# Will this change to a Trainium2 kernel pass its check?

The kernel runs 3 model parts in a row (dcn, ernie, nllbd) on the 8 cores of one Trainium2 chip. It is written with Tile and Bass and kept as a source tree under src/, which a build step joins into one file. The check builds it, runs it in the instruction-level simulator with the race detector on, and compares the outputs with a reference. The source before the change passes.

## The change

~~~diff
--- a/src/common/exchange.py
+++ b/src/common/exchange.py
@@ -31,6 +31,11 @@
         each = ENGINES // len(pairs)
         plan = lambda rank: [(rank ^ 1, dst, src, each) for dst, src in pairs]
         self._full(plan, [d for d, _ in pairs], late)
+    def die(self, landing, source, late=3000):
+        slot = self.free.pop(0)
+        plan = lambda rank: [(rank ^ q, landing[:, q - 1], source(q), 5) for q in (1, 2, 3)]
+        self._send(slot, plan)
+        self.c.wait_inc(slot, 15, acquire=[landing], expected_ns=late)
     def gather_half(self, dst, src, late=3000):
         plan = lambda rank: [(2 * p + rank % 2, dst(rank // 2), src, 4) for p in range(4)]
         self._full(plan, [dst(p) for p in range(4)], late)
--- a/src/common/norms.py
+++ b/src/common/norms.py
@@ -3,6 +3,7 @@
 ACT = mybir.ActivationFunctionType
 TABLES = "natural_log_exp_and_others"
 def rstd(k, out, var, eps, scale=1.0):
+    k.nc.scalar.preload_act_table_set(TABLES)
     k.nc.scalar.activation(out, var, ACT.Ln, bias=k.eps[eps][: out.shape[0], :], scale=scale)
     k.nc.scalar.activation(out, out, ACT.Exp, scale=-0.5)
 def column_sums(k, bank, parts, width):
--- a/src/common/softmax.py
+++ b/src/common/softmax.py
@@ -2,7 +2,7 @@
 ALU = mybir.AluOpType
 ACT = mybir.ActivationFunctionType
 AX = mybir.AxisListType
-def rows(k, scores, out, cols, parts, scale, scaler=None):
+def rows(k, scores, out, cols, parts, scale):
     nc, n = k.nc, len(scores)
     top, total, inv = (cols[:, i : i + 1] for i in range(3))
     for i, s in enumerate(scores):
@@ -16,5 +16,5 @@
         nc.vector.tensor_tensor(total, parts[:, 1, 0:1], parts[:, 1, 1:2], op=ALU.add)
     nc.vector.reciprocal(inv, total if n > 1 else parts[:, 1, 0:1])
     for o in out:
-        (scaler or nc.vector).tensor_scalar(o, o, inv, None, op0=ALU.mult)
+        nc.vector.tensor_scalar(o, o, inv, None, op0=ALU.mult)
 
--- a/src/common/stream.py
+++ b/src/common/stream.py
@@ -1,13 +1,15 @@
+import math
 from concourse import mybir
 from src.common.spmd import span
-SLOT = 8 * 1024
+SLOT = 4 * 1024
 def fetch(tc, engine, sem, moves, tiles):
     with tc.tile_critical(done={(sem, 16 * len(moves)): tiles}):
         for dst, src in moves:
             engine.dma_start(out=dst, in_=src).then_inc(sem, 16)
 class Load:
-    def __init__(self, name, shape, parts, slots=1):
-        self.name, self.shape, self.parts, self.slots = name, shape, parts, slots
+    def __init__(self, name, shape, parts):
+        self.name, self.shape, self.parts = name, shape, parts
+        self.slots = -(-2 * math.prod(shape) // SLOT)
 class Stream:
     def __init__(self, tc, pool, base, slots, engine):
         self.tc, self.pool, self.base, self.n, self.engine = tc, pool, base, slots, engine
--- a/src/dcn/out.py
+++ b/src/dcn/out.py
@@ -10,10 +10,11 @@
         t = k.new(f"dcn.out{i}")
         k.nc.scalar.copy(t[:], pt[:n].rearrange("p m f -> p (m f)"))
         tiles.append(t)
+        yield 0.8
     def pieces(rank):
         cols = slice(rank % 2 * c.HALF, (rank % 2 + 1) * c.HALF)
         return [
             (c.rows_of(k.y0, tile, cols), t[:], share) for t, tile, share in zip(tiles, c.row_tiles(rank // 2), (4, 6, 6))
         ]
-    return k.exchange.to_rank0(pieces)
+    k.done0 = k.exchange.to_rank0(pieces)
 
--- a/src/dcn/plan.py
+++ b/src/dcn/plan.py
@@ -31,9 +31,9 @@
     ("dcn.small", (128, 3, c.ROWS), F32, "dcn.d3", "dcn.d3"),
     ("dcn.yo", BLOCK, BF16, "dcn.d3", "late.mlp"),
     ("dcn.yp", (128, c.KT, 2 * c.NEXT), BF16, "dcn.load", "ernie.qkv"),
-    ("dcn.out0", (c.LEAD, c.HALF), BF16, "early.mlp", "early.mlp"),
-    ("dcn.out1", (c.NEXT, c.HALF), BF16, "early.mlp", "early.mlp"),
-    ("dcn.out2", (c.NEXT, c.HALF), BF16, "early.mlp", "early.mlp"),
+    ("dcn.out0", (c.LEAD, c.HALF), BF16, "late.attn", "late.attn"),
+    ("dcn.out1", (c.NEXT, c.HALF), BF16, "late.attn", "late.attn"),
+    ("dcn.out2", (c.NEXT, c.HALF), BF16, "late.attn", "late.attn"),
 ]
 SHARED = ["dcn.x1p", "dcn.x2p", "dcn.h1p", "dcn.h2p", "dcn.stat.p", "dcn.yp"]
 def loads(ins, core):
@@ -43,6 +43,6 @@
         return Load("dcn." + n, shape, rows_own_first(core, w[n], c.HALF, full))
     def d1(i):
         return Load(f"dcn.d1.{i}", shape, rows_own_first(core, w["d1"], c.HALF, slice(i * c.HALF, (i + 1) * c.HALF)))
-    d2 = Load("dcn.d2", (4 * c.KT, c.HALF), rows_own_first(core, w["d2"], 2 * c.HALF, full), slots=2)
+    d2 = Load("dcn.d2", (4 * c.KT, c.HALF), rows_own_first(core, w["d2"], 2 * c.HALF, full))
     return [square("c0"), d1(0), square("c1"), d1(1), square("c2"), d2, square("d3")]
 
--- a/src/ernie/attention.py
+++ b/src/ernie/attention.py
@@ -44,7 +44,7 @@
     def weights(self, s, turn, ps):
         p = self.p[:, turn % 3]
         out = [p[:, 4 * i : 4 * i + x.shape[1] // 128].rearrange("p t n -> p (t n)") for i, x in enumerate(ps)]
-        softmax.rows(self.k, ps, out, self.k["ernie.st"][:, s], self.k["ernie.tops"][:, s], c.SCALE, self.k.nc.gpsimd)
+        softmax.rows(self.k, ps, out, self.k["ernie.st"][:, s], self.k["ernie.tops"][:, s], c.SCALE)
         return p
     def mix(self, s, turn, p):
         k, nc, tiles = self.k, self.k.nc, s // 2 + 1
@@ -53,11 +53,11 @@
         for t in range(tiles):
             nc.tensor.transpose(pt[:, t, :], p[:, t, :], k.ident[:])
         flipped = self.pt[:, turn % 2, :tiles]
-        (nc.scalar.copy if turn % 2 else nc.vector.tensor_copy)(flipped, pt[:, :tiles])
+        nc.scalar.copy(flipped, pt[:, :tiles])
         out = k.arena.bank(mixed[turn % len(mixed)], (128, 128), F32, name="mix")
         for t in range(tiles):
             nc.tensor.matmul(out[:], lhsT=k["ernie.v"][:, t, :], rhs=flipped[:, t, :], start=t == 0, stop=t == tiles - 1)
         at = s * c.ROWS - self.part.first
         mo = self.mo[:, :, at : at + c.ROWS]
-        (nc.vector.tensor_copy if turn % 2 else nc.scalar.copy)(mo, out[:].rearrange("p (h n) -> p h n", n=c.ROWS))
+        nc.vector.tensor_copy(mo, out[:].rearrange("p (h n) -> p h n", n=c.ROWS))
 
--- a/src/ernie/config.py
+++ b/src/ernie/config.py
@@ -10,7 +10,7 @@
 UNITS = TOK // ROWS
 KEYS = 32
 KEY_TILES = TOK // KEYS
-HIDDEN = 1536
+HIDDEN = 768
 MT = HIDDEN // 128
 SCALE = 0.088388348
 EPS = 1e-6
@@ -26,15 +26,18 @@
     def span(self):
         return slice(self.first, self.first + self.n)
     @property
+    def matmul(self):
+        return self.n / 1900 + 0.002
+    @property
     def units(self):
         return list(reversed(range(self.first // ROWS, (self.first + self.n) // ROWS)))
-EARLY = Part("early", 0, 48, 6, (48,))
-LATE = Part("late", 48, 144, 3, (72, 72))
+EARLY = Part("early", 0, 48, 3, (48,))
+LATE = Part("late", 48, 144, 1, (72, 72))
 def shards():
-    cols = (None, "hbm")
-    out = {f"ernie_w_{n}": cols for n in ("q", "k", "v", "o", "gate", "up")}
-    out["ernie_w_down"] = ("hbm", None)
-    return out
+    die = ("core_b", "hbm")
+    out = {f"ernie_w_{n}": (None, "hbm") for n in ("q", "k", "v", "o")}
+    out |= {f"ernie_w_{n}": (None, die) for n in ("gate", "up")}
+    return out | {"ernie_w_down": (die, None)}
 def rows_of(view, first, n, at):
     return view.rearrange("(n s) f -> n s f", s=STRIDE)[first : first + n, at, :].rearrange("n o f -> n (o f)")
 
--- a/src/ernie/mlp.py
+++ b/src/ernie/mlp.py
@@ -4,66 +4,44 @@
 from src.ernie import config as c
 ALU = mybir.AluOpType
 ACT = mybir.ActivationFunctionType
-class Group:
-    def __init__(self, k, part, first, banks):
-        self.k, self.part, self.first, self.banks = k, part, first, banks
-    def open(self):
-        n = self.part.group
-        self.acc = [Accumulators(self.k, [b], 512 // n, n, used=self.part.n) for b in self.banks]
-    def project(self, half):
-        k = self.k
-        gx = k[self.part.name + ".gx"][:, half * c.KT : (half + 1) * c.KT]
-        for name, acc in zip(("gate", "up"), self.acc):
-            for m in range(self.part.group):
-                chunk, column = divmod(self.first + m, 4)
-                w = k.stream.get(f"ernie.{name}.{chunk}")
-                how = dict(column=column - m, first=half == 0, last=half == 1)
-                project(k, acc, [m], [(w, half * c.KT, gx, c.KT)], **how)
-    def finish(self):
-        k, nc, part = self.k, self.k.nc, self.part
-        n, act = part.group, k[part.name + ".act"]
-        gate, value = (a.tiles[0][:, :, : part.n] for a in self.acc)
-        r = norms.over(k[part.name + ".r"][:], n)
-        g, s, u = (act[:, i] for i in range(3))
-        nc.vector.tensor_tensor(g, gate, r, op=ALU.mult)
-        nc.scalar.activation(s, g, ACT.Silu)
-        nc.vector.tensor_tensor(u, value, r, op=ALU.mult)
-        nc.vector.tensor_tensor(k[part.name + ".hid"][:, self.first : self.first + n, :], s, u, op=ALU.mult)
-def up(k, part, pairs, heads, ready):
-    for n in ("act", "hid"):
-        k.new(f"{part.name}.{n}")
-    groups = [Group(k, part, s, pairs[i % len(pairs)]) for i, s in enumerate(range(0, c.MT, part.group))]
-    cost = part.group * c.KT * 2 * (part.n / 1900 + 0.002)
-    for g in groups[:heads]:
-        g.open()
-        g.project(0)
-        yield cost
-    ready()
-    yield 0.5
-    for i, g in enumerate(groups):
-        if i >= heads:
-            g.open()
-            g.project(0)
-            yield cost
-        g.project(1)
-        g.finish()
-        yield cost
+def up(k, part, pairs):
+    name, n, width = part.name, part.group, 2 * part.n
+    hid, act, gx = k.new(name + ".hid"), k.new(name + ".act"), k[name + ".gx"][:].rearrange("p b a n -> p b (a n)")
+    weights = [k.stream.get("ernie." + w) for w in ("gate", "up")]
+    for turn, first in enumerate(range(0, c.MT, n)):
+        accs = [Accumulators(k, [b], 512 // n, n, used=width) for b in pairs[turn % len(pairs)]]
+        for acc, w in zip(accs, weights):
+            project(k, acc, range(n), [(w, 0, gx, 2 * c.KT)], column=first)
+            yield n * 2 * c.KT * 2 * part.matmul
+        gate, value = (a.tiles[0][:, :, :width] for a in accs)
+        _join(k, gate, value, norms.over(k[name + ".r"][:], n), act[:, turn % 2], hid[:, first : first + n, :])
+        yield 0.3
+def _join(k, gate, value, r, work, out):
+    g, s, u = (work[:, i] for i in range(3))
+    k.nc.vector.tensor_tensor(g, gate, r, op=ALU.mult)
+    k.nc.scalar.activation(s, g, ACT.Silu)
+    k.nc.vector.tensor_tensor(u, value, r, op=ALU.mult)
+    k.nc.vector.tensor_tensor(out, s, u, op=ALU.mult)
 def down(k, part, banks):
-    nc, name = k.nc, part.name
-    w, hid = [k.stream.get(f"ernie.down.{i}") for i in range(3)], k[name + ".hid"]
-    send, out, x = k.new(name + ".part"), k.new(name + ".yo"), k[name + ".x1"]
-    for own in (0, 1):
-        acc = Accumulators(k, banks[own], 512 // (c.KT // len(banks[own])), c.KT, used=part.n)
-        parts = [(w[i], 0, hid[:, 4 * i : 4 * i + 4, :], 4) for i in range(3)]
+    nc, name, n = k.nc, part.name, part.n
+    w, hid = k.stream.get("ernie.down"), k[name + ".hid"]
+    send, out, x, pp = k.new(name + ".part"), k.new(name + ".yo"), k[name + ".x1"], k[name + ".pp"]
+    for half in (1, 0):
+        use = banks[1 - half]
+        acc = Accumulators(k, use, 512 // (c.KT // len(use)), c.KT, used=2 * n)
         for m in range(c.KT):
-            project(k, acc, [m], parts, column=0 if own else c.KT)
-            yield c.MT * (part.n / 1900 + 0.002)
+            project(k, acc, [m], [(w, 0, hid, c.MT)], column=half * c.KT)
+            yield c.MT * 2 * part.matmul
         for m in range(c.KT):
-            if own:
-                nc.vector.tensor_tensor(x[:, m, :], acc(m), x[:, m, :], op=ALU.add)
+            both = acc(m).rearrange("p (a n) -> p a n", a=2)
+            if half:
+                nc.scalar.copy(send[:, 0:3:2, m, :], both)
             else:
-                nc.scalar.copy(send[:, m, :], acc(m))
-        if not own:
-            k.exchange.swap([(k[name + ".pp"][:], send[:])])
-    nc.vector.tensor_tensor(out[:], x[:], k[name + ".pp"][:], op=ALU.add)
+                nc.scalar.copy(send[:, 1, m, :], both[:, 1])
+                nc.vector.tensor_tensor(x[:, m, :], both[:, 0], x[:, m, :], op=ALU.add)
+    k.exchange.die(pp[:], lambda q: send[:, q - 1])
+    yield 1.0
+    nc.vector.tensor_tensor(pp[:, 0], pp[:, 0], pp[:, 1], op=ALU.add)
+    nc.vector.tensor_tensor(x[:], x[:], pp[:, 2], op=ALU.add)
+    nc.vector.tensor_tensor(out[:], x[:], pp[:, 0], op=ALU.add)
 
--- a/src/ernie/oproj.py
+++ b/src/ernie/oproj.py
@@ -7,28 +7,28 @@
     nc, name = k.nc, part.name
     w = k.stream.get("ernie.o")
     acc = Accumulators(k, banks, 512 // (c.KT // len(banks)), c.KT, used=part.n)
-    mo, mp = k[name + ".mo"], k[name + ".mp"]
-    for m in range(c.KT):
-        project(k, acc, [m], [(w, 0, mo, c.HEADS)], last=False)
-    yield c.KT * c.HEADS * (part.n / 1900 + 0.002)
-    for m in range(c.KT):
-        project(k, acc, [m], [(w, c.HEADS, mp, c.HEADS)], first=False)
-    yield c.KT * c.HEADS * (part.n / 1900 + 0.002)
+    for half, mixed in enumerate((k[name + ".mo"], k[name + ".mp"])):
+        for m in range(c.KT):
+            project(k, acc, [m], [(w, half * c.HEADS, mixed, c.HEADS)], first=half == 0, last=half == 1)
+        yield c.KT * c.HEADS * part.matmul
     x, xo = k.new(name + ".x1"), k.new(name + ".x1o")
     for m in range(c.KT):
         at = slice(64 + part.first, 64 + part.first + part.n)
         nc.vector.tensor_tensor(x[:, m, :], acc(m), k["dcn.yo"][:, m, at], op=ALU.add)
     nc.vector.tensor_copy(xo[:], x[:])
-    k.exchange.swap([(k[name + ".x1p"][:], xo[:])])
+    k.exchange.die(k[name + ".x1p"][:], lambda q: xo[:])
     k.new(name + ".gx"), k.new(name + ".sq")
     _scaled(k, part, 0, xo[:])
-def _scaled(k, part, half, x):
-    gx, sq = (k[f"{part.name}.{n}"][:, half * c.KT : (half + 1) * c.KT, :] for n in ("gx", "sq"))
+    yield 1.5
+def _scaled(k, part, q, x):
+    half, pair = q % 2, q // 2
+    gx, sq = (k[f"{part.name}.{n}"][:, half * c.KT : (half + 1) * c.KT, pair, :] for n in ("gx", "sq"))
     norms.gain_and_square(k, x, gx, sq, lambda i: k.ernie_vec.col("g_m", half * c.KT + i))
 def peer(k, part, bank):
     name = part.name
-    _scaled(k, part, 1, k[name + ".x1p"][:])
-    r = k.new(name + ".r")
-    ps = norms.column_sums(k, bank, [k[name + ".sq"][:]], part.n)
+    for q in (1, 2, 3):
+        _scaled(k, part, q, k[name + ".x1p"][:, q - 1])
+    r, sq = k.new(name + ".r"), k[name + ".sq"][:].rearrange("p b a n -> p b (a n)")
+    ps = norms.column_sums(k, bank, [sq], 2 * part.n)
     norms.rstd(k, r[:], ps[:], c.EPS, scale=1.0 / (2 * c.HALF))
 
--- a/src/ernie/plan.py
+++ b/src/ernie/plan.py
@@ -32,7 +32,7 @@
 SHARED = ["ernie.kvall"]
 def part_buffers(part):
     n, tiles, name = part.n, part.units[0] // 2 + 1, part.name
-    block, both = (128, c.KT, n), (128, 2 * c.KT, n)
+    block = (128, c.KT, n)
     attn, rest = name + ".attn", name + ".mlp"
     own = [
         ("p", (128, 3, tiles, 128), BF16, attn, attn),
@@ -40,16 +40,17 @@
         ("mo", (128, c.HEADS, n), BF16, attn, rest),
         ("x1", block, F32, rest, rest),
         ("x1o", block, BF16, rest, rest),
-        ("gx", both, BF16, rest, rest),
-        ("sq", both, BF16, rest, rest),
-        ("r", (128, n), F32, rest, rest),
-        ("act", (128, 3, part.group, n), BF16, rest, rest),
-        ("hid", (128, c.MT, n), BF16, rest, rest),
-        ("part", block, BF16, rest, rest),
+        ("gx", (128, 2 * c.KT, 2, n), BF16, rest, rest),
+        ("sq", (128, 2 * c.KT, 2, n), BF16, rest, rest),
+        ("r", (128, 2 * n), F32, rest, rest),
+        ("act", (128, 2, 3, part.group, 2 * n), BF16, rest, rest),
+        ("hid", (128, c.MT, 2 * n), BF16, rest, rest),
+        ("part", (128, 3, c.KT, n), BF16, rest, rest),
         ("yo", block, BF16, rest, rest),
         *((f"out{i}", (rows, c.HALF), BF16, rest, rest) for i, rows in enumerate(part.tiles)),
     ]
-    landing = [("mp", (128, c.HEADS, n), BF16), ("x1p", block, BF16), ("pp", block, BF16)]
+    three = (128, 3, c.KT, n)
+    landing = [("mp", (128, c.HEADS, n), BF16), ("x1p", three, BF16), ("pp", three, BF16)]
     own += [(s, shape, d, "dcn.load", rest) for s, shape, d in landing]
     return [(f"{name}.{s}", *spec) for s, *spec in own]
 BUFFERS += part_buffers(c.EARLY) + part_buffers(c.LATE)
@@ -66,16 +67,11 @@
     ]
     out = [Load("ernie.kv", (8, 2 * c.DIM), both)]
     out += [Load(f"ernie.q.{i}", (8, cut), cols("q", i)) for i in range(2)]
-    out += [Load("ernie.o", (16, cut), rows_own_first(core, w["o"], 1024, slice(0, cut)), slots=2)]
-    for i in range(c.HIDDEN // cut):
-        out += [Load(f"ernie.{n}.{i}", (8, cut), cols(n, i)) for n in ("gate", "up")]
-    own, other = core.halves(c.HALF)
-    for i in range(3):
-        rows = w["down"][i * 512 : (i + 1) * 512, :]
-        parts = [
-            (lambda t, h=h: t[:, :, h * cut : (h + 1) * cut], rows[:, span(at, cut)].rearrange("(k p) n -> p k n", p=128))
-            for h, at in enumerate((own, other))
-        ]
-        out.append(Load(f"ernie.down.{i}", (4, 2 * cut), parts))
-    return out
+    out += [Load("ernie.o", (16, cut), rows_own_first(core, w["o"], 1024, slice(0, cut)))]
+    out += [Load(f"ernie.{n}", (8, c.HIDDEN), cols(n, 0, c.HIDDEN)) for n in ("gate", "up")]
+    parts = [
+        (lambda t, h=h: t[:, :, h * cut : (h + 1) * cut], w["down"][:, span(at, cut)].rearrange("(k p) n -> p k n", p=128))
+        for h, at in enumerate(core.halves(c.HALF))
+    ]
+    return out + [Load("ernie.down", (c.MT, 2 * cut), parts)]
 
--- a/src/nllbd/layer.py
+++ b/src/nllbd/layer.py
@@ -4,6 +4,7 @@
 def run(k, banks, fill):
     attention.buffers(k)
     x0, x1, x2, out = k["nllbd.take"], k.new("nllbd.x1"), k.new("nllbd.x2"), k.new("nllbd.out")
+    fill(EXCHANGE)
     inputs.norm(k, x0, "a", banks[2:4], fill)
     attention.own(k, banks, fill)
     fill(EXCHANGE)
--- a/src/nllbd/memory.py
+++ b/src/nllbd/memory.py
@@ -14,6 +14,9 @@
         for j in range(c.MEM_TILES):
             nc.tensor.transpose(pt[:, j, :], n[:, j, i * 128 : (i + 1) * 128], k.ident[:])
         (nc.scalar.copy if i % 2 else nc.vector.tensor_copy)(t[:, i, :], pt[:].rearrange("p t n -> p (t n)"))
+        yield 0.4
     proj.heads(k, proj.small(k, "ck"), t, "b_ck", k.new("nllbd.ck")[:], banks[0])
+    yield 1.0
     proj.rows(k, proj.small(k, "cv"), t, c.MEM_TILES, "b_cv", k.new("nllbd.cv")[:], banks[1])
+    yield 1.5
 
--- a/src/nllbd/plan.py
+++ b/src/nllbd/plan.py
@@ -51,5 +51,5 @@
     def whole(name, shape):
         return Load("nllbd." + name, shape, [(lambda t: t[:], w(name))])
     small = [(lambda t, i=i: t[:, i], w(n)) for i, n in enumerate(SMALL)]
-    return [Load("nllbd.small", (8, 8, 128), small, slots=2), whole("up", (8, c.HIDDEN)), whole("down", (32, 128))]
+    return [Load("nllbd.small", (8, 8, 128), small), whole("up", (8, c.HIDDEN)), whole("down", (32, 128))]
 
--- a/src/schedule.py
+++ b/src/schedule.py
@@ -29,7 +29,7 @@
     "late.attn": {"early.attn", "early.mlp", "nllbd.mem", "nllbd.run"},
     "late.mlp": {"early.mlp", "nllbd.mem", "nllbd.run"},
 }
-RING = 15
+RING = 27
 def buffers():
     ring = [("ring", (128, RING * SLOT // 2), BF16, STAGES[0], STAGES[-1])]
     fixed = [(n, s, d, STAGES[0], STAGES[-1]) for n, s, d in consts.BUFFERS]
@@ -51,10 +51,10 @@
             k.new(name)
         shared = [k[n][:] for n in landing] + [k.y0[:, :], k.y1[:, :]]
         me = {e: Core(e) for e in (nc.sync, nc.scalar)}
-        load.fetch(k, load.tiles(k), me)
+        load.vectors(k, nc.scalar)
+        load.fetch(k, load.tiles(k), {nc.sync: me[nc.sync]})
         k.stream = Stream(tc, k.arena.sbuf_pool, k.arena.where["ring"], RING, nc.sync)
         k.stream.follow(loads(ins, me[nc.sync]))
-        load.vectors(k, nc.scalar)
         consts.build(k)
         k.exchange = stack.enter_context(Exchange(tc, sems=48, shared=shared))
         nc.scalar.preload_act_table_set(norms.TABLES)
@@ -68,16 +68,15 @@
         attention.values(k, 0)
         memory.fetch(k, k.nc.sync)
         nllbd_tables.fetch(k, k.nc.sync)
-        front(k, early)
+        rest = other_work(k, late)
+        front(k, early, lambda budget: spend(rest, budget))
         k.nllbd_vec.turn(5)
         nllbd_tables.mask(k)
-        memory.run(k, [6, 7])
-        done0 = dcn_out.send(k, [6, 7])
-        done1 = ernie_out.send(k, early)
-        rest = late_steps(k, late)
+        spend(memory.run(k, [6, 7]), 1e9)
         layer.run(k, [4, 5, 6, 7], lambda budget: spend(rest, budget))
         spend(rest, 1e9)
-        store(k, 0, [(*done0, k.y0[:, :])], k.y0[:, :])
+        done1 = k.done1
+        store(k, 0, [(*k.done0, k.y0[:, :])], k.y0[:, :])
         store(k, 1, [(*done1, k.y1[:, :]), (*k.done2, k.y1[:, :])], k.y1[:, :])
         k.exchange.finish()
 def spend(steps, budget):
@@ -103,23 +102,29 @@
     norm.finish(k)
     last.peer()
     norm.output(k, last.acc)
-def late_steps(k, part):
+def other_work(k, part):
     yield from attention.Attention(k, part, [0, 1], [2], [3]).steps()
+    yield from dcn_out.send(k, [0, 1])
     yield from oproj.run(k, part, [0, 1])
-    yield from mlp.up(k, part, [(2, 3), (0, 1)], 1, lambda: oproj.peer(k, part, 0))
-    yield from mlp.down(k, part, [[0, 1], [2, 3]])
+    oproj.peer(k, part, 2)
+    yield 1.0
+    yield from mlp.up(k, part, [(2, 3), (0, 1)])
+    yield from mlp.down(k, part, [[0, 1, 2, 3]] * 2)
     ernie_out.turn(k, part, [0, 1])
     k.done2 = ernie_out.send(k, part)
-    for name in ("ernie.o", *(f"ernie.{n}.{i}" for n in ("gate", "up", "down") for i in range(3))):
-        k.stream.release(name)
+    k.stream.release(*("ernie." + n for n in ("o", "gate", "up", "down")))
     yield 2.0
 def store(k, i, waits, gathered):
     k.exchange.on_rank0(waits, [ET.SP], lambda: k.nc.sync.dma_start(out=k.outs[i][:, :], in_=gathered))
-def front(k, part):
-    spend(attention.Attention(k, part, [0, 1], [2, 3], [4, 5]).steps(), 1e9)
-    spend(oproj.run(k, part, [6, 7]), 1e9)
-    spend(mlp.up(k, part, [(0, 1), (2, 3)], 2, lambda: oproj.peer(k, part, 4)), 1e9)
-    spend(mlp.down(k, part, [[5], [6]]), 1e9)
-    ernie_out.turn(k, part, [7])
+def front(k, part, fill):
+    spend(attention.Attention(k, part, [4, 5], [6], [7]).steps(), 1e9)
+    fill(5.0)
+    spend(oproj.run(k, part, [4]), 1e9)
+    fill(2.5)
+    oproj.peer(k, part, 5)
+    spend(mlp.up(k, part, [(6, 7), (4, 5)]), 1e9)
+    spend(mlp.down(k, part, [[6], [7]]), 1e9)
+    ernie_out.turn(k, part, [4])
     inputs.hand_over(k, k[part.name + ".out0"])
+    k.done1 = ernie_out.send(k, part)
 
~~~

## Review

The question for this read is how stages, the overlap table, the ring and the order of calls are set in src/schedule.py.

~~~text
$ cat -n src/schedule.py | sed -n '1,80p'
1	from contextlib import ExitStack
2	from concourse import mybir
3	from src.common import consts, norms
4	from src.common.arena import Arena
5	from src.common.exchange import Exchange
6	from src.common.kernel import Kernel
7	from src.common.spmd import Core
8	from src.common.stream import SLOT, Stream
9	from src.dcn import config as dcn_config
10	from src.dcn import cross, deep, load, norm
11	from src.dcn import out as dcn_out
12	from src.dcn import plan as dcn_plan
13	from src.ernie import attention, mlp, oproj, qkv
14	from src.ernie import config as ernie_config
15	from src.ernie import out as ernie_out
16	from src.ernie import plan as ernie_plan
17	from src.ernie import tables as ernie_tables
18	from src.nllbd import config as nllbd_config
19	from src.nllbd import inputs, layer, memory
20	from src.nllbd import plan as nllbd_plan
21	from src.nllbd import tables as nllbd_tables
22	BF16 = mybir.dt.bfloat16
23	ET = mybir.EngineType
24	STAGES = [
25	    *("dcn.load", "dcn.c0", "dcn.d1", "dcn.c1", "dcn.d2", "dcn.d3", "ernie.qkv"),
26	    *("early.attn", "early.mlp", "nllbd.mem", "nllbd.run", "late.attn", "late.mlp"),
27	]
28	BESIDE = {
29	    "late.attn": {"early.attn", "early.mlp", "nllbd.mem", "nllbd.run"},
30	    "late.mlp": {"early.mlp", "nllbd.mem", "nllbd.run"},
31	}
32	RING = 15
33	def buffers():
34	    ring = [("ring", (128, RING * SLOT // 2), BF16, STAGES[0], STAGES[-1])]
35	    fixed = [(n, s, d, STAGES[0], STAGES[-1]) for n, s, d in consts.BUFFERS]
36	    return ring + fixed + dcn_plan.BUFFERS + ernie_plan.BUFFERS + nllbd_plan.BUFFERS
37	def shards():
38	    return dcn_config.shards() | ernie_config.shards() | nllbd_config.shards()
39	def loads(ins, core):
40	    return dcn_plan.loads(ins, core) + ernie_plan.loads(ins, core) + nllbd_plan.loads(ins, core)
41	def run(tc, ins, outs):
42	    nc = tc.nc
43	    k = Kernel(tc, ins, outs)
44	    with ExitStack() as stack:
45	        k.arena = Arena(tc, STAGES, buffers(), BESIDE)
46	        k.arena.open(stack)
47	        k.y0 = nc.dram_tensor("y0_rank0", [1024, 1024], BF16)
48	        k.y1 = nc.dram_tensor("y1_rank0", [768, 1024], BF16)
49	        landing = dcn_plan.SHARED + ernie_plan.SHARED + nllbd_plan.SHARED
50	        for name in landing:
51	            k.new(name)
52	        shared = [k[n][:] for n in landing] + [k.y0[:, :], k.y1[:, :]]
53	        me = {e: Core(e) for e in (nc.sync, nc.scalar)}
54	        load.fetch(k, load.tiles(k), me)
55	        k.stream = Stream(tc, k.arena.sbuf_pool, k.arena.where["ring"], RING, nc.sync)
56	        k.stream.follow(loads(ins, me[nc.sync]))
57	        load.vectors(k, nc.scalar)
58	        consts.build(k)
59	        k.exchange = stack.enter_context(Exchange(tc, sems=48, shared=shared))
60	        nc.scalar.preload_act_table_set(norms.TABLES)
61	        stages(k, me)
62	def stages(k, me):
63	    with k.tc.manual_schedule(engines={ET.PE, ET.Activation, ET.DVE, ET.Pool}):
64	        first_layer(k, me)
65	        early, late = ernie_config.EARLY, ernie_config.LATE
66	        qkv.own(k)
67	        qkv.peer(k)
68	        attention.values(k, 0)
69	        memory.fetch(k, k.nc.sync)
70	        nllbd_tables.fetch(k, k.nc.sync)
71	        front(k, early)
72	        k.nllbd_vec.turn(5)
73	        nllbd_tables.mask(k)
74	        memory.run(k, [6, 7])
75	        done0 = dcn_out.send(k, [6, 7])
76	        done1 = ernie_out.send(k, early)
77	        rest = late_steps(k, late)
78	        layer.run(k, [4, 5, 6, 7], lambda budget: spend(rest, budget))
79	        spend(rest, 1e9)
80	        store(k, 0, [(*done0, k.y0[:, :])], k.y0[:, :])
~~~

The question for this read is how spend, the first front steps and late_steps are ordered in lines 80 to 124 of src/schedule.py.

~~~text
$ cat -n src/schedule.py | sed -n '80,124p'
80	        store(k, 0, [(*done0, k.y0[:, :])], k.y0[:, :])
81	        store(k, 1, [(*done1, k.y1[:, :]), (*k.done2, k.y1[:, :])], k.y1[:, :])
82	        k.exchange.finish()
83	def spend(steps, budget):
84	    while budget > 0 and (t := next(steps, None)) is not None:
85	        budget -= t
86	def first_layer(k, me):
87	    nc = k.nc
88	    load.turn(k)
89	    ernie_tables.fetch(k, me[nc.scalar], nc.scalar)
90	    k.dcn_vec.turn(6)
91	    k.dcn_vec.add("d3", "n", dcn_config.KT)
92	    k.tmp = k.new("dcn.tmp")
93	    cross.layer(k, 0, [0, 1])
94	    deep.first(k, 0, [2, 3])
95	    cross.layer(k, 1, [0, 1])
96	    deep.first(k, 1, [4, 5])
97	    cross.layer(k, 2, [0, 1])
98	    deep.second(k, 0, 2, lambda: norm.center(k, 6))
99	    deep.second(k, 1, 3, lambda: norm.variance(k, 7))
100	    ernie_tables.build(k, 6)
101	    last = deep.Third(k, [0, 1, 4, 5])
102	    last.own()
103	    norm.finish(k)
104	    last.peer()
105	    norm.output(k, last.acc)
106	def late_steps(k, part):
107	    yield from attention.Attention(k, part, [0, 1], [2], [3]).steps()
108	    yield from oproj.run(k, part, [0, 1])
109	    yield from mlp.up(k, part, [(2, 3), (0, 1)], 1, lambda: oproj.peer(k, part, 0))
110	    yield from mlp.down(k, part, [[0, 1], [2, 3]])
111	    ernie_out.turn(k, part, [0, 1])
112	    k.done2 = ernie_out.send(k, part)
113	    for name in ("ernie.o", *(f"ernie.{n}.{i}" for n in ("gate", "up", "down") for i in range(3))):
114	        k.stream.release(name)
115	    yield 2.0
116	def store(k, i, waits, gathered):
117	    k.exchange.on_rank0(waits, [ET.SP], lambda: k.nc.sync.dma_start(out=k.outs[i][:, :], in_=gathered))
118	def front(k, part):
119	    spend(attention.Attention(k, part, [0, 1], [2, 3], [4, 5]).steps(), 1e9)
120	    spend(oproj.run(k, part, [6, 7]), 1e9)
121	    spend(mlp.up(k, part, [(0, 1), (2, 3)], 2, lambda: oproj.peer(k, part, 4)), 1e9)
122	    spend(mlp.down(k, part, [[5], [6]]), 1e9)
123	    ernie_out.turn(k, part, [7])
124	    inputs.hand_over(k, k[part.name + ".out0"])
~~~

The question for this read is how slots, semaphores, acquire lists and the two-way swap are built in src/common/exchange.py, against which the new die method must be judged.

~~~text
$ cat -n src/common/exchange.py | sed -n '1,59p'
1	from concourse import mybir
2	from src.common.routes import ENGINES, NODE, Route, engines_in, share
3	CHIP = [list(range(8))]
4	POOL = [mybir.EngineType.Pool]
5	class Exchange:
6	    def __init__(self, tc, sems, shared):
7	        self.tc = tc
8	        self.guard = tc.collective(replica_groups=CHIP, sems=sems, shared_outs=shared)
9	    def __enter__(self):
10	        self.c = self.guard.__enter__()
11	        self.free, self.open = list(self.c.sems), []
12	        return self
13	    def __exit__(self, *args):
14	        return self.guard.__exit__(*args)
15	    def _send(self, slot, plan, done=None):
16	        for arm in self.tc.SwitchCoreId(POOL, n=NODE):
17	            moves = plan(arm.logical % 8)
18	            if not moves:
19	                continue
20	            routes = [Route(arm, to) for to, *_ in moves]
21	            scale = 2 if any(len(engines_in(r.mask)) < ENGINES for r in routes) and len({m[0] for m in moves}) == 1 else 1
22	            engines = share([r.mask for r in routes], [m[3] // scale for m in moves])
23	            transfers = [r.transfer(m[1], m[2], e, slot) for r, m, e in zip(routes, moves, engines)]
24	            self.c.remote_dma_fused(transfers, local_sem=done)
25	    def _full(self, plan, landing, late):
26	        slot, done = self.free.pop(0), self.free.pop(0)
27	        self._send(slot, plan, done)
28	        self.c.wait_inc(slot, ENGINES, acquire=landing, expected_ns=late)
29	        self.open.append(done)
30	    def swap(self, pairs, late=3000):
31	        each = ENGINES // len(pairs)
32	        plan = lambda rank: [(rank ^ 1, dst, src, each) for dst, src in pairs]
33	        self._full(plan, [d for d, _ in pairs], late)
34	    def gather_half(self, dst, src, late=3000):
35	        plan = lambda rank: [(2 * p + rank % 2, dst(rank // 2), src, 4) for p in range(4)]
36	        self._full(plan, [dst(p) for p in range(4)], late)
37	    def finish(self):
38	        for done in self.open:
39	            self.c.wait_inc(done, ENGINES, block_collective=True)
40	    def scatter(self, plan, count, landing, late=3500):
41	        slot = self.free.pop(0)
42	        self._send(slot, plan)
43	        self.c.wait_inc(slot, count, acquire=landing, expected_ns=late)
44	    def to_rank0(self, pieces):
45	        slot, total = self.free.pop(0), 0
46	        for rank in range(8):
47	            total += sum(s for *_, s in pieces(rank)) // (1 if rank < 4 else 2)
48	        self._send(slot, lambda rank: [(0, dst, src, s) for dst, src, s in pieces(rank)])
49	        return slot, total
50	    def on_rank0(self, waits, engine_types, body):
51	        for arm in self.tc.SwitchCoreId(POOL + engine_types, n=NODE):
52	            if arm.logical % 8 == 0:
53	                for slot, total, buf in waits:
54	                    self.c.wait_inc(slot, total, acquire=[buf])
55	                body()
56	    def gather_all(self, dst, src, pattern="R p f -> S p R f", late=3500):
57	        slot = self.free.pop(0)
58	        inc = self.c.remote_dma_broadcast_einops(dst, src, remote_sem=slot, repeat=pattern)
59	        self.c.wait_inc(slot, inc, acquire=[dst], expected_ns=late)
~~~

The question for this read is how the ring in src/common/stream.py places loads, releases them and guards overwrites, since slot size and counts change.

~~~text
$ cat -n src/common/stream.py | sed -n '1,51p'
1	from concourse import mybir
2	from src.common.spmd import span
3	SLOT = 8 * 1024
4	def fetch(tc, engine, sem, moves, tiles):
5	    with tc.tile_critical(done={(sem, 16 * len(moves)): tiles}):
6	        for dst, src in moves:
7	            engine.dma_start(out=dst, in_=src).then_inc(sem, 16)
8	class Load:
9	    def __init__(self, name, shape, parts, slots=1):
10	        self.name, self.shape, self.parts, self.slots = name, shape, parts, slots
11	class Stream:
12	    def __init__(self, tc, pool, base, slots, engine):
13	        self.tc, self.pool, self.base, self.n, self.engine = tc, pool, base, slots, engine
14	        self.sems = [tc.alloc_semaphore(f"slot{i}") for i in range(slots)]
15	        self.loads, self.cursor = [], 0
16	        self.owner = [None] * slots
17	        self.tiles, self.at = {}, {}
18	    def take(self, load):
19	        at = self.cursor if self.cursor + load.slots <= self.n else 0
20	        if any(self.owner[at : at + load.slots]):
21	            return None
22	        self.owner[at : at + load.slots] = [load.name] * load.slots
23	        self.cursor = (at + load.slots) % self.n
24	        name, dtype = "w_" + load.name.replace(".", "_"), mybir.dt.bfloat16
25	        self.tiles[load.name] = self.pool.tile([128, *load.shape], dtype, name=name, offset=self.base + at * SLOT)
26	        self.at[load.name] = at
27	        return self.tiles[load.name]
28	    def issue(self, load, tile):
29	        moves = [(view(tile), src) for view, src in load.parts]
30	        fetch(self.tc, self.engine, self.sems[self.at[load.name]], moves, [tile])
31	    def follow(self, loads):
32	        self.loads += loads
33	        self.pump()
34	    def pump(self):
35	        while self.loads and (tile := self.take(self.loads[0])) is not None:
36	            self.issue(self.loads.pop(0), tile)
37	    def get(self, name):
38	        assert name in self.tiles, f"{name} is not loaded: the ring is too small or out of order"
39	        return self.tiles[name]
40	    def release(self, *names):
41	        for name in names:
42	            assert name in self.owner, name
43	            self.owner = [None if o == name else o for o in self.owner]
44	        self.pump()
45	def rows_own_first(core, w, half, cols):
46	    n = half // 128
47	    parts = []
48	    for i, start in enumerate(core.halves(half)):
49	        src = w[span(start, half), cols].rearrange("(k p) n -> p k n", p=128)
50	        parts.append((lambda t, i=i: t[:, i * n : (i + 1) * n, :], src))
51	    return parts
~~~

The question for this read is how src/common/arena.py places buffers from their stage spans and how a PSUM bank is handed out.

~~~text
$ cat -n src/common/arena.py | sed -n '1,42p'
1	from concourse import bass, mybir
2	LIMIT = 207 * 1024
3	BANKS = 8
4	BANK_BYTES = 2048
5	def _size(shape, dtype):
6	    n = mybir.dt.size(dtype)
7	    for d in shape[1:]:
8	        n *= d
9	    return -(-n // 64) * 64
10	class Arena:
11	    def __init__(self, tc, stages, buffers, beside):
12	        self.tc, self.where, self.specs, self.when = tc, {}, {}, {}
13	        place = {name: i for i, name in enumerate(stages)}
14	        for name, shape, dtype, first, last in buffers:
15	            assert name not in self.specs, name
16	            self.specs[name] = (shape, dtype)
17	            used = set(stages[place[first] : place[last] + 1])
18	            self.when[name] = used, used.union(*(beside.get(s, ()) for s in used))
19	        self._place()
20	    def _meet(self, a, b):
21	        (a, near_a), (b, near_b) = self.when[a], self.when[b]
22	        return bool(a & near_b or b & near_a)
23	    def _place(self):
24	        size = {n: _size(*spec) for n, spec in self.specs.items()}
25	        for name in sorted(size, key=lambda n: (-size[n], n)):
26	            at = 0
27	            for lo, hi in sorted((self.where[o], self.where[o] + size[o]) for o in self.where if self._meet(o, name)):
28	                if at + size[name] <= lo:
29	                    break
30	                at = max(at, hi)
31	            self.where[name] = at
32	        self.top = max(self.where[n] + size[n] for n in size)
33	        assert self.top <= LIMIT, f"SBUF plan needs {self.top} bytes per partition: {sorted((-s, n) for n, s in size.items())[:50]}"
34	    def open(self, stack):
35	        self.sbuf_pool = stack.enter_context(self.tc.tile_pool(name="arena", bufs=1))
36	        self.psum_pool = stack.enter_context(self.tc.tile_pool(name="banks", bufs=1, space=bass.MemoryType.PSUM))
37	    def sb(self, name):
38	        shape, dtype = self.specs[name]
39	        return self.sbuf_pool.tile(list(shape), dtype, name=name.replace(".", "_"), offset=self.where[name])
40	    def bank(self, index, shape, dtype=mybir.dt.float32, name="acc"):
41	        assert _size(shape, dtype) <= BANK_BYTES and index < BANKS, (index, shape)
42	        return self.psum_pool.tile(list(shape), dtype, name=name, offset=index * BANK_BYTES)
~~~

The five reads showed stage overlap, ring slots and fixed bank offsets. Hazards to settle are arena sharing, ring capacity, lost completion waits on exchange sources, counts of 15, and PSUM banks. The question is which buffers src/ernie/plan.py defines, until when, and how weights load.

~~~text
$ cat -n src/ernie/plan.py | sed -n '1,80p'
1	from concourse import mybir
2	from src.common.stream import Load, rows_own_first
3	from src.common.spmd import span
4	from src.ernie import config as c
5	F32, BF16 = mybir.dt.float32, mybir.dt.bfloat16
6	BOTH = (128, 2 * c.KT, c.TOK)
7	QKV, ATTN = "ernie.qkv", "late.attn"
8	BUFFERS = [
9	    ("ernie.vec.rows", (16, 128), BF16, "dcn.load", "dcn.d3"),
10	    ("ernie.vec.cols", (128, 16), F32, "dcn.load", "late.mlp"),
11	    ("ernie.tab.n", (c.TILE, 4, c.DIM // 2), BF16, "dcn.load", "dcn.d3"),
12	    ("ernie.tab.d", (c.TILE, 4, c.DIM), BF16, "dcn.load", "dcn.d3"),
13	    ("ernie.tab", (128, 2, c.TOK), BF16, "dcn.load", QKV),
14	    ("ernie.tabr", (128, 2, c.TOK), F32, QKV, QKV),
15	    ("ernie.turn", (128, 128), BF16, "dcn.load", QKV),
16	    ("ernie.tq", (128, 2), F32, "dcn.load", "dcn.d3"),
17	    ("ernie.tk", (128, 4, c.KEYS), F32, "dcn.load", "dcn.d3"),
18	    ("ernie.mask", (128, 2, 4, c.KEYS), BF16, "dcn.load", ATTN),
19	    ("ernie.sq", BOTH, BF16, QKV, QKV),
20	    ("ernie.r", (128, c.TOK), F32, QKV, QKV),
21	    ("ernie.gx", BOTH, BF16, QKV, QKV),
22	    ("ernie.kv", (128, 2, c.TOK), BF16, QKV, "early.attn"),
23	    ("ernie.qs", (128, 2, 2, c.TOK), BF16, QKV, QKV),
24	    ("ernie.rope", (128, 2, 2, 2, c.TOK), BF16, QKV, QKV),
25	    ("ernie.kvall", (128, 4, 2, c.TOK), BF16, "dcn.load", ATTN),
26	    ("ernie.vt", (128, c.KEY_TILES, 4, c.KEYS), BF16, QKV, QKV),
27	    ("ernie.v", (128, c.KEY_TILES, c.DIM), BF16, QKV, ATTN),
28	    ("ernie.q", (128, c.UNITS, c.HEADS, c.ROWS), BF16, QKV, ATTN),
29	    ("ernie.st", (128, c.UNITS, 3), F32, QKV, ATTN),
30	    ("ernie.tops", (128, c.UNITS, 2, 2), F32, QKV, ATTN),
31	]
32	SHARED = ["ernie.kvall"]
33	def part_buffers(part):
34	    n, tiles, name = part.n, part.units[0] // 2 + 1, part.name
35	    block, both = (128, c.KT, n), (128, 2 * c.KT, n)
36	    attn, rest = name + ".attn", name + ".mlp"
37	    own = [
38	        ("p", (128, 3, tiles, 128), BF16, attn, attn),
39	        ("pt", (128, 2, tiles, 128), BF16, attn, attn),
40	        ("mo", (128, c.HEADS, n), BF16, attn, rest),
41	        ("x1", block, F32, rest, rest),
42	        ("x1o", block, BF16, rest, rest),
43	        ("gx", both, BF16, rest, rest),
44	        ("sq", both, BF16, rest, rest),
45	        ("r", (128, n), F32, rest, rest),
46	        ("act", (128, 3, part.group, n), BF16, rest, rest),
47	        ("hid", (128, c.MT, n), BF16, rest, rest),
48	        ("part", block, BF16, rest, rest),
49	        ("yo", block, BF16, rest, rest),
50	        *((f"out{i}", (rows, c.HALF), BF16, rest, rest) for i, rows in enumerate(part.tiles)),
51	    ]
52	    landing = [("mp", (128, c.HEADS, n), BF16), ("x1p", block, BF16), ("pp", block, BF16)]
53	    own += [(s, shape, d, "dcn.load", rest) for s, shape, d in landing]
54	    return [(f"{name}.{s}", *spec) for s, *spec in own]
55	BUFFERS += part_buffers(c.EARLY) + part_buffers(c.LATE)
56	SHARED += [f"{p.name}.{s}" for p in (c.EARLY, c.LATE) for s in ("mp", "x1p", "pp")]
57	def loads(ins, core):
58	    w = {n: ins[f"ernie_w_{n}"] for n in ("q", "k", "v", "o", "gate", "up", "down")}
59	    cut = c.HALF
60	    def cols(n, i, width=cut):
61	        return rows_own_first(core, w[n], c.HALF, slice(i * width, (i + 1) * width))
62	    both = [
63	        (lambda t, view=view, i=i: view(t[:, :, i * c.DIM : (i + 1) * c.DIM]), src)
64	        for i, n in enumerate(("k", "v"))
65	        for view, src in cols(n, 0, c.DIM)
66	    ]
67	    out = [Load("ernie.kv", (8, 2 * c.DIM), both)]
68	    out += [Load(f"ernie.q.{i}", (8, cut), cols("q", i)) for i in range(2)]
69	    out += [Load("ernie.o", (16, cut), rows_own_first(core, w["o"], 1024, slice(0, cut)), slots=2)]
70	    for i in range(c.HIDDEN // cut):
71	        out += [Load(f"ernie.{n}.{i}", (8, cut), cols(n, i)) for n in ("gate", "up")]
72	    own, other = core.halves(c.HALF)
73	    for i in range(3):
74	        rows = w["down"][i * 512 : (i + 1) * 512, :]
75	        parts = [
76	            (lambda t, h=h: t[:, :, h * cut : (h + 1) * cut], rows[:, span(at, cut)].rearrange("(k p) n -> p k n", p=128))
77	            for h, at in enumerate((own, other))
78	        ]
79	        out.append(Load(f"ernie.down.{i}", (4, 2 * cut), parts))
80	    return out
~~~

Exchange line 22 uses share, which src/common/exchange.py imports; line 21 defines scale with the imported engines_in. The question for this read is how src/common/routes.py assigns engines, so that the count 15 in die can be checked.

~~~text
$ cat -n src/common/routes.py | sed -n '1,25p'
1	from concourse import bass
2	from concourse.libnrt import PhysicalAddress, get_dma_mask_from_physical, logical_to_physical_core_id
3	NODE = 128
4	ENGINES = 16
5	class Route:
6	    def __init__(self, arm, rank):
7	        here = arm.pa.phys
8	        there = logical_to_physical_core_id(arm.logical - arm.logical % 8 + rank, 0, trn_type="TRN2")
9	        pa = PhysicalAddress.from_phys(there)
10	        self.pid, self.rid = pa.pnc, pa.rid
11	        self.mask = get_dma_mask_from_physical(here, there) if here != there else 0xFFFF
12	    def transfer(self, dst, src, engines, slot):
13	        to = bass.Dst(dst, rid=self.rid, pnc=self.pid, write_sem=slot.sem)
14	        return bass.RemoteDMATransfer(dma_engine_mask=mask_of(engines), srcs=[src], dsts=[to])
15	def engines_in(mask):
16	    return [e for e in range(ENGINES) if mask >> e & 1]
17	def mask_of(engines):
18	    return sum(1 << e for e in engines)
19	def share(masks, shares):
20	    taken, out = set(), {}
21	    for i in sorted(range(len(masks)), key=lambda i: len(engines_in(masks[i]))):
22	        out[i] = [e for e in engines_in(masks[i]) if e not in taken][: shares[i]]
23	        assert len(out[i]) == shares[i], (masks, shares)
24	        taken |= set(out[i])
25	    return [out[i] for i in range(len(masks))]
~~~

Lines read so far showed that release frees ring slots at call points. The question for this grep is where in src/ each stream get, release and exchange call stands, so that the ring can be stepped through.

~~~text
$ grep -rnE 'stream\.|exchange\.|\.release\(|proj\.small|\.turn\(' src
src/ernie/tables.py:26:    k.ernie_vec.turn(bank)
src/ernie/mlp.py:19:                w = k.stream.get(f"ernie.{name}.{chunk}")
src/ernie/mlp.py:53:    w, hid = [k.stream.get(f"ernie.down.{i}") for i in range(3)], k[name + ".hid"]
src/ernie/mlp.py:67:            k.exchange.swap([(k[name + ".pp"][:], send[:])])
src/ernie/attention.py:27:        self.k.exchange.swap([(self.k[f"{self.part.name}.mp"][:], self.mo[:])])
src/ernie/qkv.py:22:        project(k, k.kv_acc, range(2), [(k.stream.get("ernie.kv"), first, gx, c.KT)], **how)
src/ernie/qkv.py:24:        w = k.stream.get(f"ernie.q.{g // 2}")
src/ernie/qkv.py:37:    k.stream.release("ernie.kv")
src/ernie/qkv.py:39:    k.exchange.gather_half(lambda pair: kvall[:, pair], kv[:])
src/ernie/qkv.py:45:    k.stream.release("ernie.q.0", "ernie.q.1")
src/ernie/out.py:21:    return k.exchange.to_rank0(pieces)
src/ernie/oproj.py:8:    w = k.stream.get("ernie.o")
src/ernie/oproj.py:22:    k.exchange.swap([(k[name + ".x1p"][:], xo[:])])
src/nllbd/proj.py:9:    return k.stream.get("nllbd.small")[:, plan.SMALL.index(name)]
src/nllbd/proj.py:28:    k.exchange.gather_all(landed[:], y)
src/nllbd/layer.py:10:    proj.output(k, 0, proj.small(k, "o"), k["nllbd.m0"], "b_o", x0, x1, banks[0], fill)
src/nllbd/layer.py:14:    proj.output(k, 1, proj.small(k, "co"), k["nllbd.m1"], "b_co", x1, x2, banks[0], fill)
src/nllbd/layer.py:15:    k.stream.release("nllbd.small")
src/nllbd/layer.py:19:    proj.output(k, 2, k.stream.get("nllbd.down"), hidden, "b_down", x2, out, banks[1], fill)
src/nllbd/layer.py:20:    k.stream.release("nllbd.down")
src/nllbd/inputs.py:15:    k.exchange.scatter(plan, 8, [take[:]])
src/nllbd/mlp.py:6:    w, hid = k.stream.get("nllbd.up"), k.new("nllbd.hid")
src/nllbd/mlp.py:11:    k.stream.release("nllbd.up")
src/nllbd/mlp.py:12:    k.exchange.gather_all(k["nllbd.hall"][:], hid[:])
src/nllbd/memory.py:9:    stream.fetch(k.tc, engine, k.tc.alloc_semaphore("nllbd_mem"), [move], [n])
src/nllbd/memory.py:17:    proj.heads(k, proj.small(k, "ck"), t, "b_ck", k.new("nllbd.ck")[:], banks[0])
src/nllbd/memory.py:18:    proj.rows(k, proj.small(k, "cv"), t, c.MEM_TILES, "b_cv", k.new("nllbd.cv")[:], banks[1])
src/nllbd/attention.py:33:    k.exchange.gather_all(k[f"nllbd.m{step}"][:], out)
src/nllbd/attention.py:39:    proj.heads(k, proj.small(k, "q"), h, "b_q", qk[:, 0, :], banks[0])
src/nllbd/attention.py:40:    proj.heads(k, proj.small(k, "k"), h, "b_k", qk[:, 1, :], banks[1])
src/nllbd/attention.py:41:    proj.rows(k, proj.small(k, "v"), h, 1, "b_v", v[:], banks[2])
src/nllbd/attention.py:46:    proj.heads(k, proj.small(k, "cq"), k["nllbd.h"], "b_cq", qk[:, 0, :], banks[2])
src/schedule.py:56:        k.stream.follow(loads(ins, me[nc.sync]))
src/schedule.py:72:        k.nllbd_vec.turn(5)
src/schedule.py:82:        k.exchange.finish()
src/schedule.py:88:    load.turn(k)
src/schedule.py:90:    k.dcn_vec.turn(6)
src/schedule.py:111:    ernie_out.turn(k, part, [0, 1])
src/schedule.py:114:        k.stream.release(name)
src/schedule.py:117:    k.exchange.on_rank0(waits, [ET.SP], lambda: k.nc.sync.dma_start(out=k.outs[i][:, :], in_=gathered))
(56 lines in all)
~~~

The ring is settled: 4 KB slots give c0 at 0 to d3 at 15, kv 16, q 17 to 20, o 21 to 24, then a wrap. The change interleaves the late attention generator with the front, but its body has not been read. The question for this read is which banks, tiles and exchanges src/ernie/attention.py uses and where it yields.

~~~text
$ cat -n src/ernie/attention.py | sed -n '1,62p'
1	from concourse import mybir
2	from src.common import softmax
3	from src.ernie import config as c
4	F32, BF16 = mybir.dt.float32, mybir.dt.bfloat16
5	def values(k, bank):
6	    pt = k.arena.bank(bank, (128, c.KEY_TILES, c.DIM), BF16, name="turn")
7	    vt = k.new("ernie.vt")
8	    k.nc.scalar.copy(vt[:], k["ernie.kvall"][:, :, 1, :].rearrange("p j (t n) -> p t j n", n=c.KEYS))
9	    for t in range(c.KEY_TILES):
10	        k.nc.tensor.transpose(pt[:, t, :], vt[:, t].rearrange("p j n -> p (j n)"), k.ident[:])
11	    k.nc.vector.tensor_copy(k.new("ernie.v")[:], pt[:])
12	    k.new("ernie.st"), k.new("ernie.tops")
13	class Attention:
14	    def __init__(self, k, part, scores, turned, mixed):
15	        self.k, self.part = k, part
16	        self.banks = scores, turned, mixed
17	        self.p, self.pt, self.mo = (k.new(f"{part.name}.{n}") for n in ("p", "pt", "mo"))
18	    def steps(self):
19	        pending = None
20	        for turn, s in enumerate(self.part.units):
21	            now = (s, turn, self.weights(s, turn, self.scores(s, turn)))
22	            if pending:
23	                self.mix(*pending)
24	            pending = now
25	            yield 0.6 + 0.25 * (s // 2 + 1)
26	        self.mix(*pending)
27	        self.k.exchange.swap([(self.k[f"{self.part.name}.mp"][:], self.mo[:])])
28	        yield 1.0
29	    def scores(self, s, turn):
30	        k, nc, tiles = self.k, self.k.nc, s // 2 + 1
31	        keys = k["ernie.kvall"][:, :, 0, :].rearrange("p j (t n) -> p t j n", n=c.KEYS)
32	        rows = k["ernie.q"][:, s].rearrange("p h n -> p (h n)")
33	        banks, out = self.banks[0], []
34	        for first in range(0, tiles, 4):
35	            n = min(4, tiles - first)
36	            at = banks[(first // 4 if tiles > 4 else turn) % len(banks)]
37	            ps = k.arena.bank(at, (128, 4, 4, c.KEYS), F32, name="score")
38	            last = first + n == tiles
39	            nc.tensor.matmul(ps[:, :n], lhsT=rows, rhs=keys[:, first : first + n], start=True, stop=not last)
40	            if last:
41	                nc.tensor.matmul(ps[:, n - 1], lhsT=k.ident[:], rhs=k["ernie.mask"][:, s % 2], start=False, stop=True)
42	            out.append(ps[:, :n].rearrange("p t j n -> p (t j n)"))
43	        return out
44	    def weights(self, s, turn, ps):
45	        p = self.p[:, turn % 3]
46	        out = [p[:, 4 * i : 4 * i + x.shape[1] // 128].rearrange("p t n -> p (t n)") for i, x in enumerate(ps)]
47	        softmax.rows(self.k, ps, out, self.k["ernie.st"][:, s], self.k["ernie.tops"][:, s], c.SCALE, self.k.nc.gpsimd)
48	        return p
49	    def mix(self, s, turn, p):
50	        k, nc, tiles = self.k, self.k.nc, s // 2 + 1
51	        _, turned, mixed = self.banks
52	        pt = k.arena.bank(turned[turn % len(turned)], (128, c.KEY_TILES, 128), BF16, name="turn")
53	        for t in range(tiles):
54	            nc.tensor.transpose(pt[:, t, :], p[:, t, :], k.ident[:])
55	        flipped = self.pt[:, turn % 2, :tiles]
56	        (nc.scalar.copy if turn % 2 else nc.vector.tensor_copy)(flipped, pt[:, :tiles])
57	        out = k.arena.bank(mixed[turn % len(mixed)], (128, 128), F32, name="mix")
58	        for t in range(tiles):
59	            nc.tensor.matmul(out[:], lhsT=k["ernie.v"][:, t, :], rhs=flipped[:, t, :], start=t == 0, stop=t == tiles - 1)
60	        at = s * c.ROWS - self.part.first
61	        mo = self.mo[:, :, at : at + c.ROWS]
62	        (nc.vector.tensor_copy if turn % 2 else nc.scalar.copy)(mo, out[:].rearrange("p (h n) -> p h n", n=c.ROWS))
~~~

The change shows die without a local semaphore. The question for this grep is where lib/concourse defines remote_dma_fused, wait_inc and the mask and core mappings that decide source release and engine shares.

~~~text
$ grep -rnE 'def (remote_dma_fused|wait_inc|get_dma_mask_from_physical|logical_to_physical_core_id|tile_critical|collective|preload_act_table_set|remote_dma_broadcast_einops|_release_src|manual_schedule)' lib/concourse
(library or docs, not printed)
~~~

Source reuse is the open hazard. The question is what lib/concourse/tile.py says of sends that have no local_sem.

~~~text
$ grep -rnE local_sem lib/concourse/tile.py
(library or docs, not printed)
~~~

The grep pointed to the docstring in lib/concourse/tile.py from line 632 on. The question is whether a send without local_sem holds a source tile against later writers until its reads finish.

~~~text
$ cat -n lib/concourse/tile.py | sed -n '600,664p'
(library or docs, not printed)
~~~

Source reads without local_sem are tracked by the library. The question for the check is whether the exact arena top, the three-way engine shares and the kv send source stay harmless.

## Verdict

1. Ring: 4 KB slots place c0 to d3 at 0 to 15, kv 16, q 17 to 20, o 21 to 24. gate wraps to 0 to 2, up 3 to 5, down 6 to 8, then the NLLB loads 9 to 16, so the late weights held to the end block none.
2. Exchange: die drops local_sem. The class docstring in tile.py, lines 632 to 636, says that a send without local_sem gets a semaphore from Tile for its DMA completion, so sources stay guarded. Each rank gets 3 x 5 = 15 increments on a fresh slot, and the landings x1p and pp grow from one block to three. The masks toward ranks ^2 and ^3 were not read, so this is open; to_rank0 counting ranks 0 to 3 unscaled makes full masks likely.
3. Values: q = half + 2 * pair matches gx and send[:, q-1].
4. PSUM: front uses banks 4 to 7 and other_work 0 to 3.
5. Stages: fills inside front start late.attn, which BESIDE keeps apart from early.attn and early.mlp. The late attention costs far exceed 5.0, so late.mlp does not start in early.attn.
6. Open: the arena top was not worked out against the limit of 207 KB, and the ernie.kv send has a local_sem waited for at finish, so a new placement could expose its source. The old placement carried the same pattern; this weighs most, and a pass is likely.

Forecast: passes.

## The check

~~~text
tile_stack_dcn_ernie_nllbd.py: 37 modules, 1374 lines
Relative error of output 0 in the simulator: 4.282e-03
Relative error of output 1 in the simulator: 5.258e-03
Relative error of output 2 in the simulator: 6.212e-03
1 passed
~~~

## What the pass rests on

The check passed with relative errors up to 6.212e-03, so the open placement and mask points did not fail. The count and acquire in die guard all peer blocks. The question for this grep is whether docs/ says Tile tracks accesses by byte region or by whole tile.

~~~text
$ grep -rnE '(overlap|sub-?tile|whole tile|per tile|byte range|region).*(depend|track|wait)' docs
(library or docs, not printed)
~~~

The question for this grep is whether lib/concourse says that an empty acquire list of remote_wait_inc is refused.

~~~text
$ grep -rnE 'def remote_wait_inc|acquire.*(must|empty|needs|name)|(must|needs).*acquire' lib/concourse
(library or docs, not printed)
~~~

The docs grep pointed to lines 48 and 184 of the Tile page, which say that a tile placed by offset gets its first write only after the last use of any tile that was written before it on the same bytes, and that Tile still adds the waits for data inside a manual_schedule region; it did not settle region tracking for arrivals. The grep of lib/concourse did not settle empty lists. The question for this run is whether the count of 15 in die is what orders the reads behind all three peers.

The wait in Exchange.die announces 15 increments, the sum of 5 engines from each of three peers, before readers may touch x1p or pp. With 10, the arrivals of any two peers suffice, and the third block may still be in flight when _scaled or the final additions in down read it. The semaphore cannot tell one peer from another, so the kernel should fail with an unordered read or an ambiguous wait reported by the race detector.

~~~diff
--- a/src/common/exchange.py
+++ b/src/common/exchange.py
@@ -35,7 +35,7 @@
         slot = self.free.pop(0)
         plan = lambda rank: [(rank ^ q, landing[:, q - 1], source(q), 5) for q in (1, 2, 3)]
         self._send(slot, plan)
-        self.c.wait_inc(slot, 15, acquire=[landing], expected_ns=late)
+        self.c.wait_inc(slot, 10, acquire=[landing], expected_ns=late)
     def gather_half(self, dst, src, late=3000):
         plan = lambda rank: [(2 * p + rank % 2, dst(rank // 2), src, 4) for p in range(4)]
         self._full(plan, [dst(p) for p in range(4)], late)
~~~

The build likely succeeds and the run fails with a race detector error, most likely SemaphoreRace, because different peers' increments can meet the wait for 10; RaceCondition on early.x1p is the next candidate.

~~~text
tile_stack_dcn_ernie_nllbd.py: 37 modules, 1374 lines
E   concourse.bass_interp.WorkerFailure: Worker process crashed during simulation: 1 (exit code 1), 2 (exit code 1), 4 (exit code 1), 5 (exit code 1), 6 (exit code 1), 8 (exit code 1)
E   Worker 1 raised RuntimeError: Attempt to read data for sbuf tensor early_x1p_108 (id: 14) accessed memory that's uninitialized [len(self.mem_ids) = 152]
E   caused by RuntimeError: in instruction I-2595: OpDebugInfo(OpDebugInfoData { op_name: None, tensorizer_id: None, filename: Some("tile_stack_dcn_ernie_nllbd.py"), lineno: Some(256), bass_funcname: Some("common_norms__gain_and_square"), kernel_name: Some("test_tile_stack_dcn_ernie_nllbd:timed_kernel"), 
E   (The other workers' errors are in this exception's `raised`, and on stderr.)
1 failed
~~~

## Why

In src/common/exchange.py, `die` takes one slot, sends to three peers with 5 engines each, and announces 15 with `acquire=[landing]`, the landing being x1p or pp. With 15 the changed kernel passed. With 10 and nothing else altered, two peers' shares suffice, and worker 1 stopped on an uninitialized read of early_x1p in `gain_and_square`. The printed message does not name pp, and the runs do not isolate the ring, the stage placement, the PSUM banks or the dropped `local_sem`.

The verdict held; the try failed as forecast, but the forecast named the race detector, while the message was an uninitialized read, which is not the race detector's.

In these runs, `swap`, with 16 from one peer, and `die`, with 15 from three, announced all their senders' shares and held; `die` failed when its count left out one peer's share.

Read before the verdict: src/schedule.py:1-80, src/schedule.py:80-124, src/common/exchange.py:1-59, src/common/stream.py:1-51, src/common/arena.py:1-42, src/ernie/plan.py:1-80, src/common/routes.py:1-25, src/ernie/attention.py:1-62, lib/concourse/tile.py:600-664.
